# Will this change to a Trainium2 kernel pass its check?

The kernel runs 3 model parts in a row (pe, gru, lumina) on the 8 cores of one Trainium2 chip. It is written with Tile and Bass and kept as a source tree under src/, which a build step joins into one file. The check builds it, runs it in the instruction-level simulator with the race detector on, and compares the outputs with a reference. The source before the change passes.

## The change

~~~diff
--- a/src/common/norm.py
+++ b/src/common/norm.py
@@ -12,13 +12,15 @@
     k.act.after(k.act, m)
     m = k.act.mark(nc.scalar.activation(out=rstd, in_=ln, func=ACT.Exp, scale=-0.5))
     return m
-def feature_norm(k, x, x_mark, parts, c, sq, ln, rstd, chunks, n, width, eps, banks, out, gain, bias, free=None):
+def feature_norm(k, x, x_mark, parts, c, sq, ln, rstd, chunks, n, width, eps, banks, out, gain, bias, idle=None):
     nc, sb = k.nc, k.sb
     total = sums(k, parts, banks[0], n)
     mean = sb.bank(banks[0])[:, 0:n].unsqueeze(1).broadcast_to([P, chunks, n])
     k.dve.after(k.pe, total)
     k.dve.after(k.dve, x_mark)
     centred = k.dve.mark(nc.vector.scalar_tensor_tensor(out=c, in0=mean, scalar=-1.0 / width, in1=x, op0=ALU.mult, op1=ALU.add))
+    if idle:
+        idle(0)
     k.act.after(k.dve, centred)
     half = chunks // 2
     squares = []
@@ -26,13 +28,13 @@
         m = k.act.mark(nc.scalar.activation(out=sq[:, a:b], in_=c[:, a:b], func=ACT.Square))
         squares += [(sq[:, i], k.act, m) for i in range(a, b)]
     total = sums(k, squares, banks[1], n)
+    if idle:
+        idle(1)
     m = root(k, banks[1], n, total, width, eps, ln, rstd)
     k.dve.after(k.act, m)
     k.dve.after(k.dve, centred)
     m = k.dve.mark(nc.vector.tensor_mul(c, c, rstd.unsqueeze(1).broadcast_to([P, chunks, n])))
     k.dve.after(k.dve, m)
-    if free:
-        k.dve.after(*free)
     for i in range(chunks):
         inst = nc.vector.tensor_scalar(out=out[:, i], in0=c[:, i], scalar1=gain(i), scalar2=bias(i), op0=ALU.mult, op1=ALU.add)
     return k.dve.mark(inst)
--- a/src/common/vectors.py
+++ b/src/common/vectors.py
@@ -46,16 +46,13 @@
         at = COL[name][0]
         for i, src in enumerate((a, b)):
             batch.load(engine, k.sb.v_rows[at : at + 1, 64 * i : 64 * i + 64], ins[src][:].rearrange("(r p) -> r p", r=1))
-def turn(k, batch, bank, free):
+def turn(k, batch, bank):
     nc, sb = k.nc, k.sb
     n = N_ALL
     ps = sb.bank_bf(bank)[:, 0:n]
     batch.done(k.pe)
-    k.pe.after(*free)
-    m = k.pe.mark(nc.tensor.transpose(ps, sb.v_rows[0:n, :], sb.k_ident[0:n, 0:n]))
-    k.dve.after(k.pe, m)
-    m = k.dve.mark(nc.vector.tensor_copy(sb.v_cols[:, 0:n], ps))
-    k.dve.after(k.dve, m)
-    nc.vector.tensor_mul(sb.v_bols[:, :], col(k, "pe_b_o", 0, 8), col(k, "pe_ls_a", 0, 8))
-    return k.dve.mark(nc.vector.tensor_mul(sb.v_bdls[:, :], col(k, "pe_b_down", 0, 8), col(k, "pe_ls_m", 0, 8)))
+    k.act.after(k.pe, k.pe.mark(nc.tensor.transpose(ps, sb.v_rows[0:n, :], sb.k_ident[0:n, 0:n])))
+    k.pool.after(k.act, k.act.mark(nc.scalar.copy(sb.v_cols[:, 0:n], ps)))
+    nc.gpsimd.tensor_mul(sb.v_bols[:, :], col(k, "pe_b_o", 0, 8), col(k, "pe_ls_a", 0, 8))
+    return k.pool.chain(nc.gpsimd.tensor_mul(sb.v_bdls[:, :], col(k, "pe_b_down", 0, 8), col(k, "pe_ls_m", 0, 8)))
 
--- a/src/lumina/layer.py
+++ b/src/lumina/layer.py
@@ -4,23 +4,17 @@
     for key, out, in_ in load.projection_weights(k):
         k.stream.push(key, out, in_, [(k.pe, k.up_done[7])])
 def prefetch_late(k):
-    for key, out, in_ in (*load.mod_weights(k), *load.mlp_weights(k)):
+    for key, out, in_ in load.mlp_weights(k):
         k.stream.push(key, out, in_, [(k.pe, k.down_done)])
 class Beside:
     def __init__(self, k):
-        self.k, self.mark = k, None
-        self.silu = mod.condition(k)
-        self.batch, self.angles = enter.load_angles(k), None
-    def part(self, first, count):
-        self.mark = mod.columns(self.k, self.silu, first, count)
-        if first + count == 9:
-            mod.send(self.k, self.mark)
+        self.k, self.batch, self.angles = k, enter.load_angles(k), None
     def turn_angles(self, first):
         self.angles = enter.tables(self.k, self.batch, first)
         self.k.pe.after(self.k.act, self.angles)
     def calls(self, first):
         free = []
-        return [lambda: free.extend(first()), lambda: self.turn_angles(free)] + [lambda i=i: self.part(3 * i, 3) for i in range(3)]
+        return [lambda: free.extend(first()), lambda: self.turn_angles(free)]
 def heads(k, early, angles, x, y1):
     sb = k.sb
     y1.send(k, 0, 64, sb.g_y1[0:64, 0], (k.act, early()))
--- a/src/lumina/load.py
+++ b/src/lumina/load.py
@@ -9,8 +9,9 @@
     loads.append(("l_w_o1", sb.l_w_o[0:64, 1], ins["lumina_w_o"][128:192, :]))
     return loads
 def mod_weights(k):
-    src = rows(k, "lumina_w_mod")
-    return [(f"l_mod{i}", k.sb.l_w_mod[:, :, 384 * i : 384 * i + 384], src[:, :, 384 * i : 384 * i + 384]) for i in range(3)]
+    sb, src = k.sb, rows(k, "lumina_w_mod")
+    parts = ((sb.l_w_mod1, 768, 256), (sb.l_w_mod0, 0, 768), (sb.l_w_mod2, 1024, 128))
+    return [(f"l_mod{i}", dst[:, :, :], src[:, :, at : at + n]) for i, (dst, at, n) in enumerate(parts)]
 def mlp_weights(k):
     sb = k.sb
     return [(n, dst, rows(k, src)) for n, dst, src in (
--- a/src/lumina/mod.py
+++ b/src/lumina/mod.py
@@ -1,25 +1,30 @@
 from src.common import vectors
-from src.common.names import ACT, ALU, P
+from src.common.names import ACT, P
 from src.lumina.config import GAIN_A, GAIN_M, KC
 BANK = 7
 def vector(k, which, c=0, count=1):
     at = KC * which + c
     return k.sb.l_mod[:, :, :].rearrange("p r j -> p (r j)")[:, at : at + count]
-def condition(k):
+def condition(k, cols):
     nc, sb = k.nc, k.sb
     cond = vectors.col(k, "lumina_cond", 0, KC)
-    k.dve.after(k.act, k.act.mark(nc.scalar.activation(out=sb.l_th[:, :], in_=cond, func=ACT.Tanh, scale=0.5)))
-    k.dve.chain(nc.vector.scalar_tensor_tensor(out=sb.l_th[:, :], in0=sb.l_th[:, :], scalar=1.0, in1=cond, op0=ALU.add, op1=ALU.mult))
-    return k.dve.mark(nc.vector.tensor_scalar_mul(sb.l_silu[:, :], sb.l_th[:, :], 0.5))
+    k.act.after(*cols)
+    k.pool.after(*cols)
+    k.pool.after(k.act, k.act.mark(nc.scalar.activation(out=sb.l_th[:, :], in_=cond, func=ACT.Tanh, scale=0.5)))
+    k.pool.chain(nc.gpsimd.tensor_mul(sb.l_c0[:, :], sb.l_th[:, :], cond))
+    k.pool.chain(nc.gpsimd.tensor_add(sb.l_c0[:, :], sb.l_c0[:, :], cond))
+    return k.pool.mark(nc.gpsimd.tensor_scalar_mul(sb.l_silu[:, :], sb.l_c0[:, :], 0.5))
+def chunk(k, j, silu):
+    nc, sb = k.nc, k.sb
+    w, key, at = (sb.l_w_mod0, "l_mod1", j) if j < 6 else (sb.l_w_mod1, "l_mod0", j - 6) if j < 8 else (sb.l_w_mod2, "l_mod2", 0)
+    k.pe.after(k.pool, silu)
+    k.stream.wait(k.pe, key)
+    for c in range(KC):
+        inst = nc.tensor.matmul(sb.bank(BANK)[:, j : j + 1], lhsT=w[:, c, at * P : (at + 1) * P], rhs=sb.l_silu[:, c : c + 1], start=(c == 0), stop=(c == KC - 1))
+    return inst
 def columns(k, silu, first, count):
-    nc, sb = k.nc, k.sb
-    ps = sb.bank(BANK)
-    k.pe.after(k.dve, silu)
     for j in range(first, first + count):
-        if j % 3 == 0:
-            k.stream.wait(k.pe, f"l_mod{j // 3}")
-        for c in range(KC):
-            inst = nc.tensor.matmul(ps[:, j : j + 1], lhsT=sb.l_w_mod[:, c, j * P : (j + 1) * P], rhs=sb.l_silu[:, c : c + 1], start=(c == 0), stop=(c == KC - 1))
+        inst = chunk(k, j, silu)
     return k.pe.mark(inst)
 def send(k, mark):
     nc, sb = k.nc, k.sb
--- a/src/lumina/plan.py
+++ b/src/lumina/plan.py
@@ -6,16 +6,19 @@
 ROWS = (
     ("l_w_qkv", W0, (P, 12, 576), BF, "down", "l_qkv"),
     ("l_w_o", W0 + 13824, (P, 2, 1536), BF, "down", "l_wo"),
-    ("l_w_mod", W0 + 19968, (P, 12, 1152), BF, "gru", "gru"),
+    ("l_w_mod0", A0 + 29184, (P, 12, 768), BF, "wo", "wo"),
+    ("l_w_mod1", 4096, (P, 12, 256), BF, "att", "wo"),
+    ("l_w_mod2", A0 + 20736, (P, 12, 128), BF, "wo", "wo"),
     ("l_w_gate", W0 + 47616, (P, 12, 512), BF, "gru", "l_ff"),
     ("l_w_up", W0 + 59904, (P, 12, 512), BF, "gru", "l_ff"),
     ("l_w_down", W0 + 72192, (P, 4, 1536), BF, "gru", "l_down"),
-    ("l_silu", 3264, (P, 12), BF, "start", "gru"),
+    ("l_silu", 3264, (P, 12), BF, "start", "wo"),
     ("l_modown", 3296, (P, 9), F32, "start", "gru"),
     ("l_mod", 3360, (P, 8, 9), F32, "start", "end"),
     ("l_g1", 3648, (P, 12), F32, "start", "end"),
     ("l_g2", 3712, (P, 12), F32, "start", "end"),
     ("l_th", 3776, (P, 12), F32, "start", "gru"),
+    ("l_c0", 3872, (P, 12), F32, "start", "gru"),
     ("l_n", L0, (P, 768), BF, "l_in", "l_in"),
     ("l_nT", L0 + 1536, (P, 6, 32), BF, "l_in", "l_in"),
     ("l_nall", L0 + 2304, (P, 8, 6, 32), BF, "gru_out", "l_in"),
--- a/src/pe/first.py
+++ b/src/pe/first.py
@@ -43,6 +43,6 @@
         if i is not None:
             marks[i] = project.products(k, p, i, CHUNKS[i], [(k.act, n.copied[t - 1]), (k.dve, scaled)])
             project.raw(k, p, i, CHUNKS[i][3], marks[i])
-    k.norms, p.blank = n, blank(k)
+    k.norms, p.blank, p.last = n, blank(k), marks[2][2]
     return p
 
--- a/src/pe/layer.py
+++ b/src/pe/layer.py
@@ -1,8 +1,11 @@
 from src.common import consts, tables, vectors
 from src.common.lines import Batch
+from src.common.warm import warm
 from src.gru import layer as gru_layer
 from src.lumina import layer as lumina_layer
-from src.pe import attention, first, load, mlp, output
+from src.lumina import load as lumina_load
+from src.lumina import mod
+from src.pe import attention, first, load, mlp, output, project
 from src.pe.config import TILES
 class Loads:
     def __init__(self, k):
@@ -31,10 +34,20 @@
     load.own_rows(k, loads.own)
     for key, out, in_ in load.down_weights(k)[4:]:
         k.stream.push(key, out, in_, [(k.dve, k.norms.rows[TILES - 1])])
+    for key, out, in_ in lumina_load.mod_weights(k)[:1]:
+        k.stream.push(key, out, in_, [(k.pe, projected.last)])
+    k.cols = vectors.turn(k, loads.late, project.BANK_SPARE)
+    silu = mod.condition(k, (k.pool, k.cols))
     s = attention.run(k, projected)
-    cols = vectors.turn(k, loads.late, 0, s.max_ring.read[s.max_ring.count - 2])
     x_mark = output.own_transposed(k, loads.own, (2, 3), (s.max_ring.read[s.max_ring.count - 1],) * 2)
-    h2 = output.run(k, x_mark, s)
+    for key, out, in_ in lumina_load.mod_weights(k)[1:]:
+        k.stream.push(key, out, in_, [(k.dve, x_mark)])
+    def idle(i):
+        k.pe.after(k.dve, s.divided[2, 1])
+        k.mod = mod.columns(k, silu, 5 * i, 5 - i)
+        warm(k, 6, 4)
+    h2 = output.run(k, x_mark, s, idle)
+    mod.send(k, k.mod)
     tables.use(k, tables.GELU)
     act, x2_mark = mlp.up(k, h2)
     tables.use(k, tables.GATES)
--- a/src/pe/output.py
+++ b/src/pe/output.py
@@ -16,10 +16,11 @@
         k.dve.after(k.pe, k.pe.mark(inst))
         mark = k.dve.mark(nc.vector.tensor_copy(sb.pe_xT[:, 4 * half : 4 * half + 4], ps))
     return mark
-def run(k, x_mark, attention):
+def run(k, x_mark, attention, idle):
     nc, sb = k.nc, k.sb
     bias = sb.v_bols[:, :].unsqueeze(2).broadcast_to([P, KC, OWN])
     k.dve.after(k.dve, x_mark)
+    k.dve.after(k.pool, k.cols)
     for h in range(2):
         k.dve.after(k.pe, attention.weighed[2, 9, h])
     added = k.dve.mark(nc.vector.tensor_tensor(out=sb.pe_x2[:, :, :], in0=sb.pe_xT[:, :, :], in1=bias, op=ALU.add))
@@ -44,6 +45,6 @@
     k.wo_done = k.pe.n
     return norm.feature_norm(
         k, sb.pe_x2[:, :, :], read[KC - 1], parts, sb.pe_c[:, :, :], sb.pe_sq[:, :, :], sb.pe_rstd[:, 1], sb.pe_rstd[:, 0], KC, OWN, WIDTH,
-        sb.k_eps[:, 0:1], BANKS_NORM, sb.pe_h2[:, :, :], lambda i: vectors.col(k, "pe_g_m", i), lambda i: vectors.col(k, "pe_b_m", i),
+        sb.k_eps[:, 0:1], BANKS_NORM, sb.pe_h2[:, :, :], lambda i: vectors.col(k, "pe_g_m", i), lambda i: vectors.col(k, "pe_b_m", i), idle,
     )
 
~~~

## Review

The change moves the lumina modulation weights into three new tiles, moves vector turning before attention, and adds tensor engine work inside feature_norm. This read is to show how the plan file places tiles, which phases bound their lives, and which offsets A0, W0 and L0 hold.

~~~text
$ cat -n src/lumina/plan.py | sed -n '1,60p'
1	from src.common.names import BF, F32, P
2	from src.pe.plan import A0
3	W0 = 68608
4	V0 = 4096
5	L0, L1 = A0, A0 + 29184 + 18048
6	ROWS = (
7	    ("l_w_qkv", W0, (P, 12, 576), BF, "down", "l_qkv"),
8	    ("l_w_o", W0 + 13824, (P, 2, 1536), BF, "down", "l_wo"),
9	    ("l_w_mod", W0 + 19968, (P, 12, 1152), BF, "gru", "gru"),
10	    ("l_w_gate", W0 + 47616, (P, 12, 512), BF, "gru", "l_ff"),
11	    ("l_w_up", W0 + 59904, (P, 12, 512), BF, "gru", "l_ff"),
12	    ("l_w_down", W0 + 72192, (P, 4, 1536), BF, "gru", "l_down"),
13	    ("l_silu", 3264, (P, 12), BF, "start", "gru"),
14	    ("l_modown", 3296, (P, 9), F32, "start", "gru"),
15	    ("l_mod", 3360, (P, 8, 9), F32, "start", "end"),
16	    ("l_g1", 3648, (P, 12), F32, "start", "end"),
17	    ("l_g2", 3712, (P, 12), F32, "start", "end"),
18	    ("l_th", 3776, (P, 12), F32, "start", "gru"),
19	    ("l_n", L0, (P, 768), BF, "l_in", "l_in"),
20	    ("l_nT", L0 + 1536, (P, 6, 32), BF, "l_in", "l_in"),
21	    ("l_nall", L0 + 2304, (P, 8, 6, 32), BF, "gru_out", "l_in"),
22	    ("l_xT", L1, (P, 6, 32), BF, "l_in", "l_wo"),
23	    ("l_angx", W0 + 84480, (P, 8, 2, 32, 2), BF, "gru", "gru"),
24	    ("l_angn", W0 + 86528, (P, 2, 2, 32), BF, "gru", "gru"),
25	    ("l_cosT", W0 + 86784, (P, 256), BF, "gru", "l_qkv"),
26	    ("l_sinT", W0 + 87296, (P, 256), BF, "gru", "l_qkv"),
27	    ("l_recv", V0, (P, 8, 384), BF, "l_in", "l_down"),
28	    ("l_h2all", V0 + 6144, (P, 8, 12, 32), BF, "l_in", "l_ff"),
29	    ("l_hT", V0 + 12288, (P, 12, 256), BF, "l_in", "l_qkv"),
30	    ("l_sq", V0 + 18432, (P, 3, 256), BF, "l_qkv", "l_qkv"),
31	    ("l_rs", V0 + 19968, (P, 3, 256), F32, "l_qkv", "l_qkv"),
32	    ("l_ln", V0 + 23040, (P, 3, 256), F32, "l_qkv", "l_qkv"),
33	    ("l_qg", V0 + 26112, (P, 3, 256), BF, "l_qkv", "l_qkv"),
34	    ("l_t1", V0 + 27648, (P, 3, 256), BF, "l_qkv", "l_qkv"),
35	    ("l_t2", V0 + 29184, (P, 3, 256), BF, "l_qkv", "l_qkv"),
36	    ("l_qa", V0 + 30720, (P, 3, 256), BF, "l_in", "l_att"),
37	    ("l_ka", V0 + 32256, (P, 3, 256), BF, "l_in", "l_att"),
38	    ("l_va", V0 + 33792, (P, 2, 3, 128), BF, "l_in", "l_att"),
39	    ("l_PT", V0 + 35328, (P, 3, 2, 256), BF, "l_att", "l_att"),
40	    ("l_lnr", V0 + 38400, (P, 2, 256), F32, "l_att", "l_att"),
41	    ("l_rl", V0 + 40448, (P, 2, 256), F32, "l_att", "l_att"),
42	    ("l_m2", V0 + 42496, (P, 6), F32, "l_att", "l_att"),
43	    ("l_mix", V0 + 42528, (P, 2, 256), BF, "l_att", "l_wo"),
44	    ("l_send", V0 + 43552, (P, 8, 12, 32), BF, "l_wo", "l_down"),
45	    ("l_x2", V0 + 18432, (P, 12, 32), F32, "l_wo", "l_down"),
46	    ("l_x2b", V0 + 19968, (P, 12, 32), BF, "l_wo", "l_wo"),
47	    ("l_c", V0 + 20736, (P, 12, 32), F32, "l_wo", "l_wo"),
48	    ("l_sq2", V0 + 22272, (P, 12, 32), BF, "l_wo", "l_wo"),
49	    ("l_rstd", V0 + 23040, (P, 2, 32), F32, "l_wo", "l_wo"),
50	    ("l_h2", V0 + 23296, (P, 12, 32), BF, "l_wo", "l_wo"),
51	    ("l_hid", V0 + 24064, (P, 4, 256), BF, "l_ff", "l_down"),
52	    ("l_sg", V0 + 26112, (P, 2, 256), F32, "l_ff", "l_ff"),
53	    ("l_c2", V0 + 28160, (P, 12, 32), F32, "l_down", "l_down"),
54	    ("l_y", V0 + 29696, (P, 12, 32), BF, "l_down", "end"),
55	    ("l_yn", V0 + 30464, (32, 1536), BF, "l_down", "end"),
56	)
57	HEADS_USE = (
58	    "k_mats", "k_eps", "k_minus", "v_cols", "pe_y0", "g_w_o", "g_hC", "g_b_o", "g_y1", "l_mod", "l_g1", "l_g2", "l_nall", "l_hT", "l_cosT", "l_sinT",
59	    "l_sq", "l_rs", "l_ln", "l_qg", "l_t1", "l_t2", "l_qa", "l_ka", "l_va", "l_PT", "l_lnr", "l_rl", "l_m2", "l_mix", "l_send", "l_recv", "l_w_qkv",
60	    "l_w_o",
~~~

The lumina plan gives A0 by import from src/pe/plan.py and places the old l_w_mod at W0 + 19968 with life "gru"; the new tiles sit at A0 + 29184, 4096 and A0 + 20736. Which tiles of src/pe/plan.py share those bytes, and with what lives?

~~~text
$ cat -n src/pe/plan.py | sed -n '1,75p'
1	from src.common.names import BF, F32, P
2	W_QKV, W_O, W_UP, W_DN, A0 = 4096, 10240, 26624, 92160, 157696
3	X_TILES = W_DN + 45056
4	DN_HEAD = 16
5	ROWS = (
6	    ("w_qkv", W_QKV, (P, 3, 8, P), BF, "start", "qkv"),
7	    ("w_o", W_O, (P, 8, 1024), BF, "start", "wo"),
8	    ("w_up", W_UP, (P, 8, 8, 512), BF, "start", "up"),
9	    ("w_dn", W_DN, (P, DN_HEAD, 1024), BF, "start", "down"),
10	    ("w_dn_tail", W_DN + DN_HEAD * 2048, (P, 32 - DN_HEAD, 1024), BF, "att", "down"),
11	    ("pe_x", X_TILES, (P, 10, 1024), BF, "start", "qkv"),
12	    ("pe_hT", A0, (P, 8, 1280), BF, "start", "qkv"),
13	    ("pe_hn", W_DN + 32768, (P, 4, 1024), BF, "start", "qkv"),
14	    ("pe_qb", A0 + 24576, (P, 2, 512), BF, "start", "qkv"),
15	    ("pe_t1", A0 + 26624, (P, 2, 512), BF, "start", "qkv"),
16	    ("pe_t2", W_DN + 40960, (P, 2, 512), BF, "start", "qkv"),
17	    ("pe_cvb", A0 + 28672, (P, P), F32, "start", "qkv"),
18	    ("pe_qa", A0 + 29184, (P, 2, 1280), BF, "start", "att"),
19	    ("pe_ka", A0 + 34304, (P, 2, 1280), BF, "start", "att"),
20	    ("pe_va", A0 + 39424, (P, 10, 256), BF, "start", "att"),
21	    ("pe_cosT", A0 + 44544, (P, 1280), BF, "start", "qkv"),
22	    ("pe_sinT", A0 + 47104, (P, 1280), BF, "start", "qkv"),
23	    ("pe_mixall", A0 + 49664, (P, 8, 160), BF, "start", "wo"),
24	    ("v_bqkv", A0 + 53504, (1, 3, P), BF, "start", "qkv"),
25	    ("pe_angn", A0 + 52224, (P, 2, 10, 32), BF, "start", "qkv"),
26	    ("pe_angx", W_DN + 43008, (P, 8, 2, 32, 2), BF, "start", "qkv"),
27	    ("pe_PT0", A0, (P, 10, 512), BF, "att", "att"),
28	    ("pe_PT1", A0 + 10240, (P, 10, 512), BF, "att", "att"),
29	    ("pe_m2", A0 + 20480, (P, 2, 8, 2), F32, "att", "att"),
30	    ("pe_m1", A0 + 20608, (P, 2, 8), F32, "att", "att"),
31	    ("pe_ln", A0 + 20672, (P, 512), F32, "att", "att"),
32	    ("pe_rl", A0 + 22720, (P, 512), F32, "att", "att"),
33	    ("pe_mix", A0 + 24768, (P, 8, 160), BF, "att", "wo"),
34	    ("pe_xo", A0 + 44544, (P, 2, 1024), BF, "att", "att"),
35	    ("pe_xT", A0 + 52224, (P, 8, 160), BF, "att", "wo"),
36	    ("pe_x2", A0, (P, 8, 160), F32, "wo", "down"),
37	    ("pe_x2b", A0 + 5120, (P, 8, 160), BF, "wo", "wo"),
38	    ("pe_c", A0 + 7680, (P, 8, 160), F32, "wo", "wo"),
39	    ("pe_sq", A0 + 12800, (P, 8, 160), BF, "wo", "wo"),
40	    ("pe_h2", A0 + 15360, (P, 8, 160), BF, "wo", "up"),
41	    ("pe_rstd", A0 + 17920, (P, 2, 160), F32, "wo", "wo"),
42	    ("pe_hid", A0 + 29184, (P, 32, 160), BF, "up", "down"),
43	    ("pe_y0", A0 + 19200, (P, 8, 160), BF, "down", "gru_out"),
44	    ("pe_y0n", A0 + 21760, (P, 2, 1024), BF, "down", "gru"),
45	)
~~~

Tiles at A0 + 29184 through A0 + 47616 overlay pe_qa, pe_ka, pe_va, pe_cosT, pe_sinT, pe_xo and pe_hid; A0 + 20736 overlays pe_ln, pe_rl, pe_y0 and pe_y0n; 4096 overlays w_qkv. Open hazards: overwrites under late attention readers, bank sharing, and semaphore order. Which engines last read these tiles in attention?

~~~text
$ cat -n src/pe/attention.py | sed -n '1,80p'
1	from src.common import softmax, tables
2	from src.common.names import AXIS, P
3	from src.pe.config import CHUNKS, SCALE, TILES
4	PIECES = ((0, 640), (640, 640))
5	BANKS_MAX, BANKS_SCORE, BANKS_OUT = (0, 2), (4, 5), (6, 7)
6	class State:
7	    def __init__(self):
8	        self.max_ring, self.score_ring = softmax.Pass(BANKS_MAX), softmax.Pass(BANKS_SCORE)
9	        self.rows, self.max_done, self.weighed, self.divided = {}, {}, {}, {}
10	def max_units(k, s, j):
11	    sb, nc = k.sb, k.nc
12	    _, _, t0, n, _, _ = CHUNKS[j]
13	    tiles = n // P
14	    def unit(h, t, i):
15	        q = sb.pe_qa[:, h, t0 + t * P : t0 + (t + 1) * P]
16	        k0, width = PIECES[i]
17	        softmax.max_unit(k, s.max_ring, q, sb.pe_ka[:, h], k0, width, sb.pe_m2[:, j % 2, h * 4 + t, i : i + 1])
18	    def finish():
19	        k.dve.after(*s.max_ring.read[s.max_ring.count - 1])
20	        for h in range(2):
21	            m = sb.pe_m1[:, j % 2, 4 * h : 4 * h + tiles]
22	            mark = k.dve.mark(nc.vector.reduce_max(out=m, in_=sb.pe_m2[:, j % 2, 4 * h : 4 * h + tiles], axis=AXIS.X))
23	            s.rows[j, h] = softmax.max_rows(k, m, mark, tiles, s.max_ring, sb.pe_qa[64:65, h, t0 : t0 + n])
24	    units = [lambda h=h, t=t, i=i: unit(h, t, i) for h in range(2) for t in range(tiles) for i in range(2)]
25	    return units + [finish]
26	def weigh(k, s, j, beside):
27	    sb, nc = k.sb, k.nc
28	    _, _, t0, n, each, own = CHUNKS[j]
29	    probs = (sb.pe_PT0, sb.pe_PT1)
30	    units = [(t, h) for t in range(TILES) for h in range(2)]
31	    scored, beside = {}, list(beside)
32	    for i in range(len(units) + 2):
33	        if i < len(units):
34	            t, h = units[i]
35	            k.pe.after(k.act, s.rows[j, h])
36	            free = (k.pe, s.weighed.get((j - 1, t, h)))
37	            scored[i] = softmax.score_unit(k, s.score_ring, sb.pe_qa[:, h, t0 : t0 + n], sb.pe_ka[:, h, t * P : (t + 1) * P], n, SCALE, probs[h][:, t, 0:n], free)
38	        if beside:
39	            beside.pop(0)()
40	        if i >= 2:
41	            t, h = units[i - 2]
42	            if t == 0:
43	                k.pe.after(k.dve, s.divided.get((j - 1, h)))
44	            s.weighed[j, t, h] = softmax.value_unit(k, sb.bank(BANKS_OUT[h])[:, 0:n], sb.pe_va[:, t, h * P : h * P + P], probs[h][:, t, 0:n], scored[i - 2], t == 0, t == TILES - 1)
45	    for rest in beside:
46	        rest()
47	    last = TILES - 1
48	    outs = [(BANKS_OUT[h], s.weighed[j, last, h], h == 1) for h in range(2)]
49	    inverse = softmax.inverse_sums(k, outs, n, sb.pe_ln, sb.pe_rl, (k.dve, s.divided.get((j - 1, 1))))
50	    k.dve.after(k.act, inverse)
51	    for h in range(2):
52	        mine = slice(64 * h, 64 * h + 64)
53	        k.dve.after(k.pe, s.weighed[j, last, h])
54	        src = sb.bank(BANKS_OUT[h])[mine, 0:n].rearrange("p (c w) -> p c w", w=each)
55	        rec = sb.pe_rl[mine, 0:n].rearrange("p (c w) -> p c w", w=each)
56	        s.divided[j, h] = k.dve.mark(nc.vector.tensor_mul(sb.pe_mix[mine, :, own : own + each], src, rec))
57	    k.pool.after(k.dve, s.divided[j, 1])
58	    k.x.scatter(f"mix{j}", sb.pe_mixall[:, :, own : own + each], sb.pe_mix[:, :, own : own + each])
59	def run(k, p):
60	    s = State()
61	    last = len(CHUNKS) - 1
62	    for i in range(len(CHUNKS)):
63	        for which in range(2):
64	            k.pe.after(p.turns[i, which].adder, p.turns[i, which].done)
65	    k.pe.after(k.dve, p.values[last])
66	    k.pe.after(k.pool, p.blank)
67	    tables.use(k, tables.ATTENTION)
68	    for unit in max_units(k, s, 0):
69	        unit()
70	    for j in range(len(CHUNKS)):
71	        weigh(k, s, j, max_units(k, s, j + 1) if j + 1 < len(CHUNKS) else ())
72	    return s
~~~

This read of src/pe/output.py is to show the transposes of pe_xo, the banks and the order around feature_norm, where idle now runs.

~~~text
$ cat -n src/pe/output.py | sed -n '1,60p'
1	from src.common import norm, vectors
2	from src.common.names import ALU, P
3	from src.pe.config import EPS, KC, OWN, WIDTH
4	BANKS = (0, 1, 2, 3)
5	BANKS_NORM = (4, 5)
6	def own_transposed(k, batch, banks, free):
7	    nc, sb = k.nc, k.sb
8	    batch.done(k.pe)
9	    for half in range(2):
10	        ps = sb.bank_bf(banks[half])[:, 0 : 4 * OWN].rearrange("p (k t) -> p k t", k=4)
11	        k.pe.after(*free[half])
12	        for i in range(4):
13	            c = 4 * half + i
14	            nc.tensor.transpose(ps[:, i, 0:P], sb.pe_xo[:, 0, c * P : (c + 1) * P], sb.k_ident[:, :])
15	            inst = nc.tensor.transpose(ps[:, i, P:OWN], sb.pe_xo[0:32, 1, c * P : (c + 1) * P], sb.k_ident[0:32, 0:32])
16	        k.dve.after(k.pe, k.pe.mark(inst))
17	        mark = k.dve.mark(nc.vector.tensor_copy(sb.pe_xT[:, 4 * half : 4 * half + 4], ps))
18	    return mark
19	def run(k, x_mark, attention):
20	    nc, sb = k.nc, k.sb
21	    bias = sb.v_bols[:, :].unsqueeze(2).broadcast_to([P, KC, OWN])
22	    k.dve.after(k.dve, x_mark)
23	    for h in range(2):
24	        k.dve.after(k.pe, attention.weighed[2, 9, h])
25	    added = k.dve.mark(nc.vector.tensor_tensor(out=sb.pe_x2[:, :, :], in0=sb.pe_xT[:, :, :], in1=bias, op=ALU.add))
26	    for j in range(3):
27	        k.x.arrived(k.pe, f"mix{j}")
28	    for i in range(2):
29	        k.stream.wait(k.pe, f"w_o{i}")
30	    k.pe.after(k.dve, x_mark)
31	    read, parts = {}, []
32	    for m in range(KC):
33	        ps = sb.bank(BANKS[m % 4])[:, 0:OWN]
34	        k.pe.after(k.dve, read.get(m - 4))
35	        for r in range(KC):
36	            inst = nc.tensor.matmul(ps, lhsT=sb.w_o[:, r, m * P : (m + 1) * P], rhs=sb.pe_mixall[:, r], start=(r == 0), stop=(r == KC - 1))
37	        k.dve.after(k.pe, k.pe.mark(inst))
38	        k.dve.after(k.dve, added)
39	        read[m] = k.dve.mark(
40	            nc.vector.scalar_tensor_tensor(out=sb.pe_x2[:, m], in0=ps, scalar=vectors.col(k, "pe_ls_a", m), in1=sb.pe_x2[:, m], op0=ALU.mult, op1=ALU.add)
41	        )
42	        k.act.after(k.dve, read[m])
43	        parts.append((sb.pe_x2b[:, m], k.act, k.act.mark(nc.scalar.copy(sb.pe_x2b[:, m], sb.pe_x2[:, m]))))
44	    k.wo_done = k.pe.n
45	    return norm.feature_norm(
46	        k, sb.pe_x2[:, :, :], read[KC - 1], parts, sb.pe_c[:, :, :], sb.pe_sq[:, :, :], sb.pe_rstd[:, 1], sb.pe_rstd[:, 0], KC, OWN, WIDTH,
47	        sb.k_eps[:, 0:1], BANKS_NORM, sb.pe_h2[:, :, :], lambda i: vectors.col(k, "pe_g_m", i), lambda i: vectors.col(k, "pe_b_m", i),
48	    )
~~~

This read of src/pe/first.py is to show where marks[2][2] is set, which decides whether the l_mod0 load into the bytes of w_qkv waits for the last reader.

~~~text
$ cat -n src/pe/first.py | sed -n '1,60p'
1	from src.common import rope
2	from src.pe import norm, project
3	from src.pe.config import CHUNKS, TILES, columns
4	LAST = {3: 0, 7: 1, 9: 2}
5	IDLE = {1: 3, 2: 3, 3: 3, 6: 2, 7: 3, 9: 2}
6	def blank(k):
7	    nc, sb = k.nc, k.sb
8	    k.pool.chain(nc.gpsimd.memset(sb.pe_va[:, :, 64:192], 1.0))
9	    k.pool.chain(nc.gpsimd.memset(sb.pe_qa[64:128, :, :], 0.0))
10	    return k.pool.chain(nc.gpsimd.memset(sb.pe_ka[64:128, :, :], 1.0))
11	def run(k, loads):
12	    sb = k.sb
13	    n, p = norm.Norm(), project.Chunks()
14	    loads.consts.done(k.pe)
15	    jobs = [(sb.pe_angn[:, i, c[0] : c[0] + c[1]], columns(out, c)) for c in CHUNKS for i, out in enumerate((sb.pe_cosT, sb.pe_sinT))]
16	    tables = rope.Tables(sb.pe_angx, (4, 5))
17	    norm.stats(k, n, 0, loads.x[0])
18	    norm.rows(k, n, 0)
19	    norm.stats(k, n, 1, loads.x[1])
20	    norm.rows(k, n, 1)
21	    norm.scale(k, n, 0)
22	    norm.turn(k, n, 0, (0, 1), project.BANK_SPARE, 10)
23	    marks = {}
24	    for t in range(2, TILES + 4):
25	        if t < TILES:
26	            norm.stats(k, n, t, loads.x[t])
27	            norm.rows(k, n, t)
28	        if t - 1 < TILES:
29	            norm.scale(k, n, t - 1)
30	            norm.turn(k, n, t - 1, (0, 1), project.BANK_SPARE, IDLE.get(t - 1, 0))
31	        if t == 3:
32	            scaled, bias = project.fold(k, loads.qkv, loads.early)
33	            loads.angles.done(k.pool)
34	        if 3 <= t < 6:
35	            tables.add(k, *jobs[2 * t - 6])
36	            tables.add(k, *jobs[2 * t - 5])
37	        i = LAST.get(t - 3)
38	        if i is not None:
39	            k.pe.after(k.act, tables.copied[5])
40	            project.turn(k, p, i, CHUNKS[i], tables.copied[5], k.dve if i == 2 else k.pool)
41	            project.values(k, p, i, CHUNKS[i], marks[i][2], bias)
42	        i = LAST.get(t - 1)
43	        if i is not None:
44	            marks[i] = project.products(k, p, i, CHUNKS[i], [(k.act, n.copied[t - 1]), (k.dve, scaled)])
45	            project.raw(k, p, i, CHUNKS[i][3], marks[i])
46	    k.norms, p.blank = n, blank(k)
47	    return p
~~~

The meaning of marks[2][2] depends on the projection code. This read of src/pe/project.py is to show what products returns, which matrix multiplications read w_qkv, and which bank BANK_SPARE names.

~~~text
$ cat -n src/pe/project.py | sed -n '1,80p'
1	from src.common import rope
2	from src.common.names import ACT, ALU, P
3	from src.pe.config import CHUNKS, KC
4	BANK_Q, BANK_K, BANKS_TURN, BANK_V, BANK_SPARE = 2, 3, (4, 5), 6, 7
5	def fold(k, weights, early):
6	    nc, sb = k.nc, k.sb
7	    weights.done(k.pe)
8	    early.done(k.pe)
9	    ps, pv = sb.bank(BANK_Q), sb.bank(BANK_K)[:, 0:P]
10	    for i in range(2):
11	        for c in range(KC):
12	            nc.tensor.matmul(ps[:, i : i + 1], lhsT=sb.w_qkv[:, i, c], rhs=sb.v_ba[:, c : c + 1], start=(c == 0), stop=False)
13	        inst = nc.tensor.matmul(ps[:, i : i + 1], lhsT=sb.v_bqkv[:, i], rhs=sb.k_ones[0:1, 0:1], start=False, stop=True)
14	    qk = k.pe.mark(inst)
15	    for c in range(KC):
16	        nc.tensor.matmul(pv, lhsT=sb.v_ba[:, c : c + 1].broadcast_to([P, P]), rhs=sb.w_qkv[:, 2, c], start=(c == 0), stop=False)
17	    v = k.pe.mark(nc.tensor.matmul(pv, lhsT=sb.k_ones[0:1, :], rhs=sb.v_bqkv[:, 2], start=False, stop=True))
18	    early.done(k.dve)
19	    gains = k.dve.mark(nc.vector.tensor_copy(sb.v_gaf[:, :], sb.v_ga[:, :]))
20	    k.dve.after(k.pe, qk)
21	    nc.vector.tensor_copy(sb.v_cqk[:, :], ps[:, 0:2])
22	    k.act.after(k.pe, v)
23	    bias = k.act.mark(nc.scalar.copy(sb.pe_cvb[:, :], pv))
24	    k.dve.after(k.pe, v)
25	    k.dve.after(k.dve, gains)
26	    for c in range(KC):
27	        inst = nc.vector.tensor_scalar_mul(sb.w_qkv[:, :, c], sb.w_qkv[:, :, c], sb.v_gaf[:, c : c + 1])
28	    return k.dve.mark(inst), bias
29	class Chunks:
30	    def __init__(self):
31	        self.raw, self.turns, self.values = {}, {}, {}
32	def products(k, s, i, chunk, ready):
33	    nc, sb = k.nc, k.sb
34	    _, _, t0, n, _, _ = chunk
35	    for line, mark in ready:
36	        k.pe.after(line, mark)
37	    marks = []
38	    for which, bank in enumerate((BANK_Q, BANK_K)):
39	        ps = sb.bank(bank)[:, 0:n]
40	        k.pe.after(k.act, s.raw.get((i - 1, which)))
41	        for c in range(KC):
42	            inst = nc.tensor.matmul(ps, lhsT=sb.w_qkv[:, which, c], rhs=sb.pe_hT[:, c, t0 : t0 + n], start=(c == 0), stop=(c == KC - 1))
43	        marks.append(k.pe.mark(inst))
44	    ps = sb.bank(BANK_V)[:, 0:n]
45	    k.pe.after(k.dve, s.values.get(i - 1))
46	    for t in range(n // P):
47	        for c in range(KC):
48	            at = t0 + t * P
49	            inst = nc.tensor.matmul(ps[:, t * P : (t + 1) * P], lhsT=sb.pe_hT[:, c, at : at + P], rhs=sb.w_qkv[:, 2, c], start=(c == 0), stop=(c == KC - 1))
50	    marks.append(k.pe.mark(inst))
51	    return marks
52	def raw(k, s, i, n, marks):
53	    for which, bank in enumerate((BANK_Q, BANK_K)):
54	        k.act.after(k.pe, marks[which])
55	        before = s.turns.get((i - 1, which))
56	        if before:
57	            k.act.after(k.pool, before.cos)
58	        s.raw[i, which] = k.act.mark(
59	            k.nc.scalar.activation(out=k.sb.pe_qb[:, which, 0:n], in_=k.sb.bank(bank)[:, 0:n], func=ACT.Identity, bias=k.sb.v_cqk[:, which : which + 1], scale=1.0)
60	        )
61	def turn(k, s, i, chunk, tables, adder):
62	    sb = k.sb
63	    _, _, t0, n, _, _ = chunk
64	    cols = slice(t0, t0 + n)
65	    k.pool.after(k.act, tables)
66	    k.dve.after(k.act, tables)
67	    for which, dst in enumerate((sb.pe_qa, sb.pe_ka)):
68	        outs = [(slice(0, 64), dst[0:64, 0, cols]), (slice(64, 128), dst[0:64, 1, cols])]
69	        before = s.turns.get((i - 1, which))
70	        s.turns[i, which] = rope.rotate(
71	            k, sb.pe_qb[:, which, 0:n], (k.act, s.raw[i, which]), n, sb.pe_cosT[:, cols], sb.pe_sinT[:, cols], BANKS_TURN[which],
72	            (k.dve, before.sin if before else None), sb.pe_t1[:, which, 0:n], sb.pe_t2[:, which, 0:n], before, outs, adder,
73	        )
74	def values(k, s, i, chunk, mark, bias):
75	    nc, sb = k.nc, k.sb
76	    _, _, t0, n, _, _ = chunk
77	    ps = sb.bank(BANK_V)[:, 0:n].rearrange("p (t f) -> p t f", f=P)
78	    a, tiles = t0 // P, n // P
79	    k.dve.after(k.pe, mark)
80	    k.dve.after(k.act, bias)
~~~

The projection lines show that products ends with a mark after the last w_qkv read and that BANK_SPARE is 7; attention reads banks 6 and 7, output.run uses banks 0 to 5. This read of src/lumina/mod.py is to show which engine reads bank 7 in send and where l_modown goes.

~~~text
$ cat -n src/lumina/mod.py | sed -n '1,60p'
1	from src.common import vectors
2	from src.common.names import ACT, ALU, P
3	from src.lumina.config import GAIN_A, GAIN_M, KC
4	BANK = 7
5	def vector(k, which, c=0, count=1):
6	    at = KC * which + c
7	    return k.sb.l_mod[:, :, :].rearrange("p r j -> p (r j)")[:, at : at + count]
8	def condition(k):
9	    nc, sb = k.nc, k.sb
10	    cond = vectors.col(k, "lumina_cond", 0, KC)
11	    k.dve.after(k.act, k.act.mark(nc.scalar.activation(out=sb.l_th[:, :], in_=cond, func=ACT.Tanh, scale=0.5)))
12	    k.dve.chain(nc.vector.scalar_tensor_tensor(out=sb.l_th[:, :], in0=sb.l_th[:, :], scalar=1.0, in1=cond, op0=ALU.add, op1=ALU.mult))
13	    return k.dve.mark(nc.vector.tensor_scalar_mul(sb.l_silu[:, :], sb.l_th[:, :], 0.5))
14	def columns(k, silu, first, count):
15	    nc, sb = k.nc, k.sb
16	    ps = sb.bank(BANK)
17	    k.pe.after(k.dve, silu)
18	    for j in range(first, first + count):
19	        if j % 3 == 0:
20	            k.stream.wait(k.pe, f"l_mod{j // 3}")
21	        for c in range(KC):
22	            inst = nc.tensor.matmul(ps[:, j : j + 1], lhsT=sb.l_w_mod[:, c, j * P : (j + 1) * P], rhs=sb.l_silu[:, c : c + 1], start=(c == 0), stop=(c == KC - 1))
23	    return k.pe.mark(inst)
24	def send(k, mark):
25	    nc, sb = k.nc, k.sb
26	    k.dve.after(k.pe, mark)
27	    k.pool.after(k.dve, k.dve.mark(nc.vector.tensor_add(sb.l_modown[:, :], sb.bank(BANK)[:, 0:9], vectors.col(k, "lumina_b_mod", 0, 9))))
28	    k.x.gather("mod", sb.l_mod[:, :, :], sb.l_modown[:, :])
29	def gains(k):
30	    nc, sb = k.nc, k.sb
31	    k.x.arrived(k.dve, "mod")
32	    nc.vector.tensor_scalar_add(sb.l_g1[:, :], vector(k, GAIN_A, 0, KC), 1.0)
33	    return k.dve.mark(nc.vector.tensor_scalar_add(sb.l_g2[:, :], vector(k, GAIN_M, 0, KC), 1.0))
~~~

This read of src/pe/mlp.py is to show which banks mlp.up and mlp.down write, and behind which waits, since the change leaves the modulation result in bank 7 just before them.

~~~text
$ cat -n src/pe/mlp.py | sed -n '1,60p'
1	from src.common import vectors
2	from src.common.names import ACT, ALU, P
3	from src.pe.config import HIDDEN, KC, OWN
4	from src.pe.plan import DN_HEAD
5	HC = HIDDEN // P
6	BANKS = (0, 1, 2, 3, 6, 7, 4, 5)
7	BANKS_ROWS = (4, 7)
8	def up(k, ready):
9	    nc, sb = k.nc, k.sb
10	    act = {}
11	    k.pe.after(k.dve, ready)
12	    for j in range(HC):
13	        ps = sb.bank(BANKS[j % 8])[:, 0:OWN]
14	        if j % 4 == 0:
15	            k.stream.wait(k.pe, f"w_up{j // 4}")
16	        k.pe.after(k.act, act.get(j - 8))
17	        for c in range(KC):
18	            inst = nc.tensor.matmul(ps, lhsT=sb.w_up[:, j // 4, c, (j % 4) * P : (j % 4 + 1) * P], rhs=sb.pe_h2[:, c], start=(c == 0), stop=(c == KC - 1))
19	        k.act.after(k.pe, k.pe.mark(inst))
20	        act[j] = k.act.mark(nc.scalar.activation(out=sb.pe_hid[:, j], in_=ps, func=ACT.Gelu_apprx_tanh, bias=vectors.col(k, "pe_b_up", j), scale=1.0))
21	        if j % 4 == 3:
22	            k.up_done[j // 4] = k.pe.n
23	    bias = sb.v_bdls[:, :].unsqueeze(2).broadcast_to([P, KC, OWN])
24	    k.dve.after(k.dve, ready)
25	    return act, k.dve.mark(nc.vector.tensor_tensor(out=sb.pe_x2[:, :, :], in0=sb.pe_x2[:, :, :], in1=bias, op=ALU.add))
26	def down(k, act, x2_mark, follow):
27	    nc, sb = k.nc, k.sb
28	    y = {}
29	    for m in range(KC):
30	        ps = sb.bank(BANKS[m % 4])[:, 0:OWN]
31	        k.pe.after(k.act, act[24 + m % 4])
32	        k.pe.after(k.dve, y.get(m - 4))
33	        for j in range(HC):
34	            if m == 0:
35	                k.pe.after(k.act, act[j])
36	                if j % 4 == 0:
37	                    k.stream.wait(k.pe, f"w_dn{j // 4}")
38	            w = sb.w_dn[:, j] if j < DN_HEAD else sb.w_dn_tail[:, j - DN_HEAD]
39	            inst = nc.tensor.matmul(ps, lhsT=w[:, m * P : (m + 1) * P], rhs=sb.pe_hid[:, j], start=(j == 0), stop=(j == HC - 1))
40	        k.dve.after(k.pe, k.pe.mark(inst))
41	        k.dve.after(k.dve, x2_mark)
42	        y[m] = k.dve.mark(
43	            nc.vector.scalar_tensor_tensor(out=sb.pe_y0[:, m], in0=ps, scalar=vectors.col(k, "pe_ls_m", m), in1=sb.pe_x2[:, m], op0=ALU.mult, op1=ALU.add)
44	        )
45	        follow(m, y[m])
46	    k.down_done = k.pe.n
47	    return y
48	def rows(k, y):
49	    nc, sb = k.nc, k.sb
50	    a, b = sb.bank_bf(BANKS_ROWS[0]), sb.bank_bf(BANKS_ROWS[1])[0:32]
51	    for m in range(KC):
52	        k.pe.after(k.dve, y[m])
53	        nc.tensor.transpose(a[:, m * P : (m + 1) * P], sb.pe_y0[:, m, 0:P], sb.k_ident[:, :])
54	        inst = nc.tensor.transpose(b[:, m * P : (m + 1) * P], sb.pe_y0[:, m, P:OWN], sb.k_ident[:, :])
55	    turned = k.pe.mark(inst)
56	    k.act.after(k.pe, turned)
57	    k.dve.after(k.pe, turned)
58	    wide = k.act.mark(nc.scalar.copy(sb.pe_y0n[:, 0], a))
59	    return wide, k.dve.mark(nc.vector.tensor_copy(sb.pe_y0n[0:32, 1], b))
~~~

In src/lumina/mod.py line 27 the vector engine reads bank 7, and src/pe/mlp.py lines 11 to 18 write bank 7 at j=5 behind waits for ready and for the w_up loads (line 15): a hazard. This read of src/common/lines.py is to show what mark, chain and after do, and so whether the write of bank 7 in mlp.up is ordered after the vector read in mod.send.

~~~text
$ cat -n src/common/lines.py | sed -n '1,40p'
1	class Line:
2	    def __init__(self, tc, engine, name):
3	        self.e, self.name = engine, name
4	        self.sem = tc.alloc_semaphore(f"line_{name}")
5	        self.n = 0
6	        self.seen = {}
7	    def mark(self, inst):
8	        inst.then_inc(self.sem, 1)
9	        self.n += 1
10	        return self.n
11	    def chain(self, inst):
12	        value = self.mark(inst)
13	        self.after(self, value)
14	        return value
15	    def after(self, line, value):
16	        if value and self.seen.get(line.name, 0) < value:
17	            self.e.wait_ge(line.sem, value)
18	            self.seen[line.name] = value
19	class Batch:
20	    def __init__(self, tc, name):
21	        self.name, self.sem, self.n = name, tc.alloc_semaphore(f"batch_{name}"), 0
22	    def load(self, engine, out, in_):
23	        engine.dma_start(out=out, in_=in_).then_inc(self.sem, 16)
24	        self.n += 16
25	        return self
26	    def done(self, line):
27	        if line.seen.get(self.name, 0) < self.n:
28	            line.e.wait_ge(self.sem, self.n)
29	            line.seen[self.name] = self.n
~~~

Softmax holds the waits that let the attention values write bank 7 after the new copy by the scalar engine. This read of src/common/softmax.py is to show which mark value_unit waits for before its first write.

~~~text
$ cat -n src/common/softmax.py | sed -n '1,65p'
1	from src.common.names import ACT, AXIS, P
2	class Pass:
3	    def __init__(self, banks):
4	        self.banks, self.count, self.written, self.read = banks, 0, {}, {}
5	    def take(self, k):
6	        u = self.count
7	        self.count += 1
8	        if u >= len(self.banks):
9	            k.pe.after(*self.read[u - len(self.banks)])
10	        return u, self.banks[u % len(self.banks)]
11	def max_unit(k, ring, q, keys, k0, n, out):
12	    nc = k.nc
13	    u, bank = ring.take(k)
14	    ps = k.sb.bank(bank, 2)
15	    for at in range(0, n, 512):
16	        m = min(512, n - at)
17	        inst = nc.tensor.matmul(ps[:, at : at + m], lhsT=q, rhs=keys[:, k0 + at : k0 + at + m], start=True, stop=True)
18	    ring.written[u] = k.pe.mark(inst)
19	    k.dve.after(k.pe, ring.written[u])
20	    ring.read[u] = (k.dve, k.dve.mark(nc.vector.reduce_max(out=out, in_=ps[:, 0:n], axis=AXIS.X)))
21	def max_rows(k, m, mark, count, ring, q_row):
22	    nc = k.nc
23	    u, bank = ring.take(k)
24	    ps = k.sb.bank(bank)[64:65, 0 : count * P]
25	    k.pe.after(k.dve, mark)
26	    for i in range(count):
27	        inst = nc.tensor.matmul(ps[:, i * P : (i + 1) * P], lhsT=m[:, i : i + 1], rhs=k.sb.k_minus[:, :], start=True, stop=True)
28	    ring.written[u] = k.pe.mark(inst)
29	    k.act.after(k.pe, ring.written[u])
30	    ring.read[u] = (k.act, k.act.mark(nc.scalar.copy(q_row, ps)))
31	    return ring.read[u][1]
32	def score_unit(k, ring, q, keys, n, scale, probs, probs_free):
33	    nc = k.nc
34	    u, bank = ring.take(k)
35	    ps = k.sb.bank(bank)[:, 0:n]
36	    ring.written[u] = k.pe.mark(nc.tensor.matmul(ps, lhsT=keys, rhs=q, start=True, stop=True))
37	    k.act.after(k.pe, ring.written[u])
38	    k.act.after(*probs_free)
39	    ring.read[u] = (k.act, k.act.mark(nc.scalar.activation(out=probs, in_=ps, func=ACT.Exp, scale=scale)))
40	    return ring.read[u][1]
41	def value_unit(k, out, values, probs, probs_mark, first, last):
42	    k.pe.after(k.act, probs_mark)
43	    return k.pe.mark(k.nc.tensor.matmul(out, lhsT=values, rhs=probs, start=first, stop=last))
44	def inverse_sums(k, outs, n, lns, recips, free):
45	    nc, sb = k.nc, k.sb
46	    k.act.after(*free)
47	    for bank, mark, odd in outs:
48	        mine, sums = (slice(64, 128), slice(0, 64)) if odd else (slice(0, 64), slice(64, 128))
49	        k.act.after(k.pe, mark)
50	        inst = nc.scalar.activation(out=lns[mine, 0:n], in_=sb.bank(bank)[sums, 0:n], func=ACT.Ln)
51	    rows = slice(0, 128) if len(outs) == 2 else mine
52	    k.act.after(k.act, k.act.mark(inst))
53	    return k.act.mark(nc.scalar.activation(out=recips[rows, 0:n], in_=lns[rows, 0:n], func=ACT.Exp, scale=-1.0))
~~~

What the norm sums wait for is needed to place bank 7 against the ready mark. This read of src/common/norm.py is to show whether any tensor engine wait after h2 could carry the order behind the vector read in mod.send.

~~~text
$ cat -n src/common/norm.py | sed -n '1,40p'
1	from src.common.names import ACT, ALU, P
2	def sums(k, parts, bank, n):
3	    ps = k.sb.bank(bank)[:, 0:n]
4	    for i, (part, line, mark) in enumerate(parts):
5	        k.pe.after(line, mark)
6	        inst = k.nc.tensor.matmul(ps, lhsT=k.sb.k_ones[:, :], rhs=part, start=(i == 0), stop=(i == len(parts) - 1))
7	    return k.pe.mark(inst)
8	def root(k, bank, n, mark, width, eps, ln, rstd):
9	    nc = k.nc
10	    k.act.after(k.pe, mark)
11	    m = k.act.mark(nc.scalar.activation(out=ln, in_=k.sb.bank(bank)[:, 0:n], func=ACT.Ln, scale=1.0 / width, bias=eps))
12	    k.act.after(k.act, m)
13	    m = k.act.mark(nc.scalar.activation(out=rstd, in_=ln, func=ACT.Exp, scale=-0.5))
14	    return m
15	def feature_norm(k, x, x_mark, parts, c, sq, ln, rstd, chunks, n, width, eps, banks, out, gain, bias, free=None):
16	    nc, sb = k.nc, k.sb
17	    total = sums(k, parts, banks[0], n)
18	    mean = sb.bank(banks[0])[:, 0:n].unsqueeze(1).broadcast_to([P, chunks, n])
19	    k.dve.after(k.pe, total)
20	    k.dve.after(k.dve, x_mark)
21	    centred = k.dve.mark(nc.vector.scalar_tensor_tensor(out=c, in0=mean, scalar=-1.0 / width, in1=x, op0=ALU.mult, op1=ALU.add))
22	    k.act.after(k.dve, centred)
23	    half = chunks // 2
24	    squares = []
25	    for a, b in ((0, half), (half, chunks)):
26	        m = k.act.mark(nc.scalar.activation(out=sq[:, a:b], in_=c[:, a:b], func=ACT.Square))
27	        squares += [(sq[:, i], k.act, m) for i in range(a, b)]
28	    total = sums(k, squares, banks[1], n)
29	    m = root(k, banks[1], n, total, width, eps, ln, rstd)
30	    k.dve.after(k.act, m)
31	    k.dve.after(k.dve, centred)
32	    m = k.dve.mark(nc.vector.tensor_mul(c, c, rstd.unsqueeze(1).broadcast_to([P, chunks, n])))
33	    k.dve.after(k.dve, m)
34	    if free:
35	        k.dve.after(*free)
36	    for i in range(chunks):
37	        inst = nc.vector.tensor_scalar(out=out[:, i], in0=c[:, i], scalar1=gain(i), scalar2=bias(i), op0=ALU.mult, op1=ALU.add)
38	    return k.dve.mark(inst)
~~~

The norm lines show no tensor wait after h2, so bank 7 stays open between mod.send and mlp.up. A hazard stays unclosed on the lines read: the vector read of bank 7 in mod.send against the write of bank 7 at j=5 in mlp.up. Does the check on the changed kernel report it?

## Verdict

1. The change computes the modulation columns inside the first feature_norm and calls mod.send between output.run and mlp.up.
2. Heaviest risk: mod.BANK is 7. In send the vector engine's tensor_add reads bank 7, issued after the h2 mark that feature_norm returns. In mlp.up, BANKS[5] is 7; its matrix multiplication waits for that h2 mark; act.get(-3) is None. No line read makes the tensor engine wait for the later tensor_add. Before, columns and send were called from Beside, after mlp.down. The read and write are now unordered: a PSUM race, even if the read likely finishes first.
3. w_qkv bytes: l_mod0 waits for marks[2][2], set after the last product. Closed.
4. l_w_mod0 and l_w_mod2 wait for x_mark, after the transposes of pe_xo and the last division. Closed.
5. Bank 7 in attention: value_unit waits for a scalar exp issued after the scalar copy; idle waits for divided[2, 1]. Closed.
6. Keys l_mod0 to l_mod2 match their tiles in chunk. Closed.
7. Open: Tanh before the attention table load and the shorter calls list in the GRU steps; both weigh less.

Forecast: data race.

## The check

~~~text
tile_stack_pe_gru_lumina.py: 44 modules, 1661 lines
E   concourse.bass_interp.WorkerRaceCondition: Worker process crashed during simulation: 1 (exit code 1), 2 (exit code 1), 3 (exit code 1), 4 (exit code 1), 5 (exit code 1), 6 (exit code 1), 7 (exit code 1), 8 (exit code 1)
E   Worker 1 raised bass_rust.PsumBankConflict: PSUM bank conflict (core 0): PE WRITE(psum_banks) and the earlier DVE READ(psum_banks) both use PSUM bank 7, partitions 0-31, and nothing orders them: the earlier instruction is DVE instruction #140 and engine PE is only synchronized with DVE instructions through #139. Two engines may not access one 2048-byte PSUM bank within the same 32-partition quadrant at the same time, reads included and whether or not their bytes overlap (here partitions 0-127 on DVE and 0-127 on PE): the bank is one single-ported RAM per partition and the hardware does not arbitrate. On trn2 the NEFF runs to completion and NRT reports TRAINIUM_NC_ERROR_TYPE_PSUM_COLLISION (NRT_EXEC_COMPLETED_WITH_ERR, code 1004), a colliding read can return corrupted data and a colliding Activation or DVE write is mostly dropped; measured for every pairing of a PE write, an Activation read or write and a DVE read or write in one block, clean across quadrants and across banks. Order the two with a semaphore wait, or put them on different banks. (neuron-cc's scheduler fences such p
E   Prior Instruction I-1809 : DVE TensorTensor wait:S[line_pe]>=214 out=[dt.float32@timed_kernel/l_modown_181_set:[[9, 128], [1, 9]]] in=[dt.float32@psum_banks_set+3584:[[4096, 128], [1, 9]], dt.float32@timed_kernel/v_cols_106_set+80:[[128, 128], [1, 9]]] op=AluOpType.add  update:S[line_dve]++1 layer=timed_kernel
E   Current Instruction I-1865 :  PE Matmult out=[dt.float32@psum_banks_set+3584:[[4096, 128], [1, 160]]] in=[dt.bfloat16@timed_kernel/pe_h2_150_set:[[1280, 128], [1, 160]], dt.bfloat16@timed_kernel/w_up_118_set+4224:[[32768, 128], [1, 128]]] start_tensor_calc=True stop_tensor_calc=False tile_size=(128, 128) tile_position=(0, 0)  layer=timed_kernel
E   Prior READ AP: PhysicalAccessPattern(ap=[[4096, 128], [1, 9]], offset=3584, dtype=dt.float32, dynamic_ap_info=None, memref='psum_banks', memsetref='psum_banks_set', shape_register=None, bass_ap=None)
E   Current WRITE AP: PhysicalAccessPattern(ap=[[4096, 128], [1, 160]], offset=3584, dtype=dt.float32, dynamic_ap_info=None, memref='psum_banks', memsetref='psum_banks_set', shape_register=None, bass_ap=None)
E   Prior Instruction Traceback:
E     File "test_sim_stack_pe_gru_lumina.py", line 1161, in test_tile_stack_pe_gru_lumina
E       _rtest()
E     File "test_sim_stack_pe_gru_lumina.py", line 867, in test_tile_stack_pe_gru_lumina
E       _ret = tile_stack_pe_gru_lumina_kernel(tc, ins, outs)
E     File "src/main.py:35, in tile_stack_pe_gru_lumina_kernel
E       schedule__run(k)
E     File "src/schedule.py:12, in schedule__run
E       y, entry = pe_layer__run(k)
E     File "src/pe/layer.py:50, in pe_layer__run
E       lumina_mod__send(k, k.mod)
E     File "src/lumina/mod.py:32, in lumina_mod__send
E       k.pool.after(k.dve, k.dve.mark(nc.vector.tensor_add(sb.l_modown[:, :], sb.bank(lumina_mod__BANK)[:, 0:9], common_vectors__col(k, "lumina_b_mod", 0, 9))))
E   Current Instruction Traceback:
E     File "test_sim_stack_pe_gru_lumina.py", line 1161, in test_tile_stack_pe_gru_lumina
E       _rtest()
E     File "test_sim_stack_pe_gru_lumina.py", line 867, in test_tile_stack_pe_gru_lumina
E       _ret = tile_stack_pe_gru_lumina_kernel(tc, ins, outs)
E     File "src/main.py:35, in tile_stack_pe_gru_lumina_kernel
E       schedule__run(k)
E     File "src/schedule.py:12, in schedule__run
E       y, entry = pe_layer__run(k)
E     File "src/pe/layer.py:52, in pe_layer__run
E       act, x2_mark = pe_mlp__up(k, h2)
E     File "src/pe/mlp.py:18, in pe_mlp__up
E       inst = nc.tensor.matmul(ps, lhsT=sb.w_up[:, j // 4, c, (j % 4) * common_names__P : (j % 4 + 1) * common_names__P], rhs=sb.pe_h2[:, c], start=(c == 0), stop=(c == pe_config__KC - 1))
E   (The other workers' errors are in this exception's `raised`, and on stderr.)
1 failed
~~~

## Finding the cause

The run confirmed the unordered read of bank 7 by the vector engine in src/lumina/mod.py line 32 and the write by the tensor engine in src/pe/mlp.py line 18. How does src/gru/steps.py consume the shorter between list left by the change?

~~~text
$ grep -rnE 'between|BANKS|bank\(|k\.pe\.after' src/gru
src/gru/output.py:6:    ps = sb.bank(bank, 2)[0:n]
src/gru/output.py:8:        k.pe.after(line, mark)
src/gru/output.py:9:    k.pe.after(k.dve, g.compact[first + steps - 1])
src/gru/layer.py:25:def run(k, entry, between=()):
src/gru/layer.py:27:    steps.run(k, g, entry.spread, entry.last, between)
src/gru/state.py:18:        k.pe.after(line, mark)
src/gru/steps.py:4:BANKS_A, BANKS_B = (0, 1), (2, 3)
src/gru/steps.py:26:    k.pe.after(k.dve, g.mul_n.get(s - 2))
src/gru/steps.py:27:    products(k, sb.g_xT[:, :, s], sb.g_w_in, "r", sb.bank(BANKS_A[s % 2]), True, sb.g_b_in[:, :])
src/gru/steps.py:30:    k.pe.after(k.act, g.sig_z.get(s - 2))
src/gru/steps.py:31:    return products(k, sb.g_xT[:, :, s], sb.g_w_in, "z n", sb.bank(BANKS_B[s % 2]), True, sb.g_b_in[:, :])
src/gru/steps.py:36:    g.copied[s] = k.act.mark(k.nc.scalar.copy(sb.g_xn[:, s % 2], sb.bank(BANKS_B[s % 2])[:, EACH : 2 * EACH]))
src/gru/steps.py:39:    k.pe.after(k.act, g.heads[s])
src/gru/steps.py:40:    k.pe.after(k.dve, g.tails[s])
src/gru/steps.py:41:    first = products(k, h, sb.g_w_back, "r n", sb.bank(BANKS_A[s % 2]), False)
src/gru/steps.py:42:    k.pe.after(k.act, g.copied[s])
src/gru/steps.py:43:    return first, products(k, h, sb.g_w_back, "z", sb.bank(BANKS_B[s % 2]), False)
src/gru/steps.py:46:    a, b = sb.bank(BANKS_A[s % 2]), sb.bank(BANKS_B[s % 2])
src/gru/steps.py:74:def run(k, g, spread, y_last, between):
src/gru/steps.py:77:    k.pe.after(k.dve, spread)
src/gru/steps.py:78:    k.pe.after(k.dve, y_last)
src/gru/steps.py:87:        if s < len(between):
src/gru/steps.py:88:            between[s]()
~~~

This read of src/lumina/mod.py is to show send, so that the mark of tensor_add can be handed to the tensor engine.

~~~text
$ cat -n src/lumina/mod.py | sed -n '1,40p'
1	from src.common import vectors
2	from src.common.names import ACT, P
3	from src.lumina.config import GAIN_A, GAIN_M, KC
4	BANK = 7
5	def vector(k, which, c=0, count=1):
6	    at = KC * which + c
7	    return k.sb.l_mod[:, :, :].rearrange("p r j -> p (r j)")[:, at : at + count]
8	def condition(k, cols):
9	    nc, sb = k.nc, k.sb
10	    cond = vectors.col(k, "lumina_cond", 0, KC)
11	    k.act.after(*cols)
12	    k.pool.after(*cols)
13	    k.pool.after(k.act, k.act.mark(nc.scalar.activation(out=sb.l_th[:, :], in_=cond, func=ACT.Tanh, scale=0.5)))
14	    k.pool.chain(nc.gpsimd.tensor_mul(sb.l_c0[:, :], sb.l_th[:, :], cond))
15	    k.pool.chain(nc.gpsimd.tensor_add(sb.l_c0[:, :], sb.l_c0[:, :], cond))
16	    return k.pool.mark(nc.gpsimd.tensor_scalar_mul(sb.l_silu[:, :], sb.l_c0[:, :], 0.5))
17	def chunk(k, j, silu):
18	    nc, sb = k.nc, k.sb
19	    w, key, at = (sb.l_w_mod0, "l_mod1", j) if j < 6 else (sb.l_w_mod1, "l_mod0", j - 6) if j < 8 else (sb.l_w_mod2, "l_mod2", 0)
20	    k.pe.after(k.pool, silu)
21	    k.stream.wait(k.pe, key)
22	    for c in range(KC):
23	        inst = nc.tensor.matmul(sb.bank(BANK)[:, j : j + 1], lhsT=w[:, c, at * P : (at + 1) * P], rhs=sb.l_silu[:, c : c + 1], start=(c == 0), stop=(c == KC - 1))
24	    return inst
25	def columns(k, silu, first, count):
26	    for j in range(first, first + count):
27	        inst = chunk(k, j, silu)
28	    return k.pe.mark(inst)
29	def send(k, mark):
30	    nc, sb = k.nc, k.sb
31	    k.dve.after(k.pe, mark)
32	    k.pool.after(k.dve, k.dve.mark(nc.vector.tensor_add(sb.l_modown[:, :], sb.bank(BANK)[:, 0:9], vectors.col(k, "lumina_b_mod", 0, 9))))
33	    k.x.gather("mod", sb.l_mod[:, :, :], sb.l_modown[:, :])
34	def gains(k):
35	    nc, sb = k.nc, k.sb
36	    k.x.arrived(k.dve, "mod")
37	    nc.vector.tensor_scalar_add(sb.l_g1[:, :], vector(k, GAIN_A, 0, KC), 1.0)
38	    return k.dve.mark(nc.vector.tensor_scalar_add(sb.l_g2[:, :], vector(k, GAIN_M, 0, KC), 1.0))
~~~

The between list is taken only as far as it reaches (src/gru/steps.py lines 87 and 88), so its shorter form blocks nothing, and src/lumina/mod.py line 32 hands the mark of tensor_add to the pool engine alone. Does the check pass once the tensor engine waits for that mark too?

The message names PSUM bank 7: the vector TensorTensor in src/lumina/mod.py line 32 reads columns 0 to 8, and the tensor engine's Matmult in src/pe/mlp.py line 18 writes columns 0 to 159 at j=5, since BANKS[5] is 7. The reader is vector instruction 140, while the tensor engine is synchronized through 139. The wait at mlp.up line 11 takes the h2 mark, which feature_norm sets before mod.send issues the addition; act.get(-3) is None, so it adds no wait. Line 32 gives the addition's mark to the pool engine, not to the tensor engine. The change set this off with mod.send(k, k.mod) in src/pe/layer.py, placed between output.run and mlp.up; earlier, send was called from Beside, after mlp.down.

~~~diff
--- a/src/lumina/mod.py
+++ b/src/lumina/mod.py
@@ -29,7 +29,9 @@
 def send(k, mark):
     nc, sb = k.nc, k.sb
     k.dve.after(k.pe, mark)
-    k.pool.after(k.dve, k.dve.mark(nc.vector.tensor_add(sb.l_modown[:, :], sb.bank(BANK)[:, 0:9], vectors.col(k, "lumina_b_mod", 0, 9))))
+    added = k.dve.mark(nc.vector.tensor_add(sb.l_modown[:, :], sb.bank(BANK)[:, 0:9], vectors.col(k, "lumina_b_mod", 0, 9)))
+    k.pool.after(k.dve, added)
+    k.pe.after(k.dve, added)
     k.x.gather("mod", sb.l_mod[:, :, :], sb.l_modown[:, :])
 def gains(k):
     nc, sb = k.nc, k.sb
~~~

The check likely passes: the tensor engine waits for the addition's mark before the first matrix multiplication of mlp.up, so the bank 7 read precedes the write at j=5. No cycle is expected, because the addition waits for modulation columns already issued on the tensor engine. The modulation work stays in the norm.

~~~text
tile_stack_pe_gru_lumina.py: 44 modules, 1663 lines
E   concourse.bass_interp.WorkerRaceCondition: Worker process crashed during simulation: 1 (exit code 1), 3 (exit code 1), 7 (exit code 1)
E   Worker 1 raised bass_rust.RaceCondition: Multi-core race on timed_kernel/l_nall_189: prior op issued by core 0, current op issued by core 1 (detected on core 0)
E   WRITE(timed_kernel/l_nall_189) without proper synchronization with prior op READ(timed_kernel/pe_x2_146) which is core 0 DVE instruction #153, but this WRITE is only synchronized with core 0 DVE instructions through #140.
E   Prior Instruction I-2435 : DVE TensorScalarPtr wait:S[line_pe]>=253 out=[dt.bfloat16@timed_kernel/pe_y0_153_set+640:[[1280, 128], [1, 160]]] in=[dt.float32@psum_banks_set:[[4096, 128], [1, 160]], dt.float32@timed_kernel/v_cols_106_set+44:[[128, 128], [1, 1]], dt.float32@timed_kernel/pe_x2_146_set+640:[[1280, 128], [1, 160]]] op0=AluOpType.mult reverse0=False op1=AluOpType.add reverse1=False apply_transpose=False is_tensor_scalar_addr=False is_scalar_tensor_tensor=True is_tensor_tensor_scan=False negate_second_output=False  update:S[line_dve]++1 layer=timed_kernel
E   Current Instruction I-3500 :  PL RemoteDMABroadcastHostgenTriggerAnt wait:S[came_mod]>=16 out=[dt.bfloat16@timed_kernel/l_nall_189_set:[[1536, 128], [1, 1536]]] in=[dt.bfloat16@timed_kernel/l_nT_188_set:[[192, 128], [1, 192]]] contiguous_bytes=384 remote_sem=137 remote_sem_name=came_nall local_sem_update=SyncUpdate(sync_type='semaphore', id=112, ant_name='exchange_left', update_mode='sem-add-imm', update_value=16, update_reg=None) src_stride_d=0 src_stride_i=262144 src_stride_j=0 dst_stride_s=384 dst_stride_i=262144 dst_stride_j=0 dim_i=128 dim_j=1 dst_shared=False cce=0 cce_dtype=0 replica_group_size=8 port_peer_only=False  layer=timed_kernel
E   Prior READ AP: PhysicalAccessPattern(ap=[[1280, 128], [1, 160]], offset=640, dtype=dt.float32, dynamic_ap_info=None, memref='timed_kernel/pe_x2_146', memsetref='timed_kernel/pe_x2_146_set', shape_register=None, bass_ap=None)
E   Current WRITE AP: PhysicalAccessPattern(ap=[[1536, 128], [1, 192]], offset=192, dtype=dt.bfloat16, dynamic_ap_info=None, memref='timed_kernel/l_nall_189', memsetref='timed_kernel/l_nall_189_set', shape_register=None, bass_ap=None)
E   Shadow view of prior READ:844
E   Shadow view of current WRITE:2006
E   Prior Instruction Traceback:
E     File "test_sim_stack_pe_gru_lumina.py", line 1161, in test_tile_stack_pe_gru_lumina
E       _rtest()
E     File "test_sim_stack_pe_gru_lumina.py", line 867, in test_tile_stack_pe_gru_lumina
E       _ret = tile_stack_pe_gru_lumina_kernel(tc, ins, outs)
E     File "src/main.py:35, in tile_stack_pe_gru_lumina_kernel
E       schedule__run(k)
E     File "src/schedule.py:12, in schedule__run
E       y, entry = pe_layer__run(k)
E     File "src/pe/layer.py:59, in pe_layer__run
E       return pe_mlp__down(k, act, x2_mark, entry.chunk), entry
E     File "src/pe/mlp.py:43, in pe_mlp__down
E       nc.vector.scalar_tensor_tensor(out=sb.pe_y0[:, m], in0=ps, scalar=common_vectors__col(k, "pe_ls_m", m), in1=sb.pe_x2[:, m], op0=common_names__ALU.mult, op1=common_names__ALU.add)
E   Current Instruction Traceback:
E     File "test_sim_stack_pe_gru_lumina.py", line 1161, in test_tile_stack_pe_gru_lumina
E       _rtest()
E     File "test_sim_stack_pe_gru_lumina.py", line 867, in test_tile_stack_pe_gru_lumina
E       _ret = tile_stack_pe_gru_lumina_kernel(tc, ins, outs)
E     File "src/main.py:35, in tile_stack_pe_gru_lumina_kernel
E       schedule__run(k)
E     File "src/schedule.py:21, in schedule__run
E       x = lumina_enter__norm_and_send(k, g, late)
E     File "src/lumina/enter.py:34, in lumina_enter__norm_and_send
E       k.x.gather("nall", sb.l_nall[:, :, :, :].rearrange("p r c t -> p r (c t)"), sb.l_nT[:, :, :].rearrange("p c t -> p (c t)"), (k.pool, "mod"))
E     File "src/common/exchange.py:15, in gather
E       return self.send(key, dst, src, behind, repeat="R p f -> S p R f")
E     File "src/common/exchange.py:10, in send
E       self.nc.gpsimd.remote_dma_broadcast_einops(dst, src, sem, self.left, **pattern)
E     File "concourse/bass.py", line 830, in remote_dma_broadcast_einops
E   (The other workers' errors are in this exception's `raised`, and on stderr.)
1 failed
~~~

The bank 7 report is gone; the new one says that the nall write from core 1 reaches the pe_x2 bytes on core 0 without order after mlp.down, its guard being the arrival of mod. Which other exchanges exist in src/, and behind which arrivals?

~~~text
$ grep -rnE '\.gather\(|\.scatter\(|arrived\(|departed\(|\.send\(|class Rows|remote_dma' src
src/pe/output.py:28:        k.x.arrived(k.pe, f"mix{j}")
src/pe/layer.py:50:    mod.send(k, k.mod)
src/pe/layer.py:55:        k.x.departed(line, k.x.sent)
src/pe/attention.py:58:    k.x.scatter(f"mix{j}", sb.pe_mixall[:, :, own : own + each], sb.pe_mix[:, :, own : own + each])
src/schedule.py:17:            y0.send(k, 0, 128, sb.pe_y0n[:, 0], (k.act, wide))
src/schedule.py:18:            y0.send(k, 128, 32, sb.pe_y0n[0:32, 1], (k.dve, narrow))
src/schedule.py:22:        y1.send(k, 64, 32, sb.g_y1[0:32, 1], (k.act, late))
src/schedule.py:23:        y0.arrived(k, k.sp)
src/schedule.py:27:        y1.arrived(k, k.sp)
src/schedule.py:31:        y2.send(k, 0, 32, sb.l_yn[:, :], (k.act, rows))
src/schedule.py:32:        k.x.departed(k.pool, k.x.sent)
src/schedule.py:33:        y2.arrived(k, k.sp)
src/common/results.py:2:class Rows:
src/common/results.py:9:        k.x.send(key, self.buf[:, at : at + n, :], src, repeat="R p f -> S R p f")
src/common/results.py:11:    def arrived(self, k, line):
src/common/results.py:13:            k.x.arrived(line, key)
src/common/exchange.py:8:            self.arrived(*behind)
src/common/exchange.py:10:        self.nc.gpsimd.remote_dma_broadcast_einops(dst, src, sem, self.left, **pattern)
src/common/exchange.py:11:        self.sent += self.nc.gpsimd.remote_dma_broadcast_local_sem_inc
src/common/exchange.py:15:        return self.send(key, dst, src, behind, repeat="R p f -> S p R f")
src/common/exchange.py:17:        return self.send(key, dst, src, behind, rearrange="R p S f -> S p R f")
src/common/exchange.py:18:    def arrived(self, line, key):
src/common/exchange.py:23:    def departed(self, line, sent):
src/lumina/reduce.py:6:    k.x.departed(line, free)
src/lumina/reduce.py:11:    k.x.scatter(key, k.sb.l_recv[:, :, :], k.sb.l_send[:, :, :, :].rearrange("p s m t -> p s (m t)"), (k.pool, behind))
src/lumina/reduce.py:14:    k.x.arrived(k.pe, key)
src/lumina/output.py:39:    k.x.gather("h2", sb.l_h2all[:, :, :, :].rearrange("p r c t -> p r (c t)"), sb.l_h2[:, :, :].rearrange("p c t -> p (c t)"), (k.pool, "att"))
src/lumina/layer.py:20:    y1.send(k, 0, 64, sb.g_y1[0:64, 0], (k.act, early()))
src/lumina/mlp.py:8:    k.x.arrived(k.pe, "h2")
src/lumina/mod.py:35:    k.x.gather("mod", sb.l_mod[:, :, :], sb.l_modown[:, :])
src/lumina/mod.py:38:    k.x.arrived(k.dve, "mod")
src/lumina/enter.py:34:    k.x.gather("nall", sb.l_nall[:, :, :, :].rearrange("p r c t -> p r (c t)"), sb.l_nT[:, :, :].rearrange("p c t -> p (c t)"), (k.pool, "mod"))
src/lumina/enter.py:57:    k.x.arrived(k.dve, "nall")
~~~

This read of src/lumina/enter.py is to show norm_and_send with the nall gather, and what has arrived at the pool engine before it.

~~~text
$ cat -n src/lumina/enter.py | sed -n '1,66p'
1	from src.common import consts, rope
2	from src.common.lines import Batch
3	from src.common.names import ALU, P
4	from src.lumina import load, mod
5	from src.lumina.config import EPS, KC, SHIFT_A, XC
6	BANK_X, BANK_N, BANKS_ANGLES = 5, 6, (4, 7)
7	def turn(k, rows, mark, bank, out, copier):
8	    ps = k.sb.bank_bf(bank)[:, 0 : XC * 32]
9	    k.pe.after(*mark)
10	    for c in range(XC):
11	        inst = k.nc.tensor.transpose(ps[:, c * 32 : (c + 1) * 32], rows[:, c * P : (c + 1) * P], k.sb.k_ident[0:32, 0:32])
12	    copier.after(k.pe, k.pe.mark(inst))
13	    copy = k.nc.scalar.copy if copier is k.act else k.nc.vector.tensor_copy
14	    return copier.mark(copy(out.rearrange("p c t -> p (c t)"), ps))
15	def norm_and_send(k, g, rows_mark):
16	    nc, sb = k.nc, k.sb
17	    y = sb.g_y1[0:32, 1]
18	    k.dve.after(k.act, rows_mark)
19	    for i in range(2):
20	        inst = nc.vector.bn_stats(sb.v_st[0:32, 0, i], y[:, 384 * i : 384 * i + 384])
21	    k.dve.chain(inst)
22	    stats = k.dve.mark(nc.vector.bn_aggr(sb.v_mv[0:32, 0], sb.v_st[0:32, 0].rearrange("p a b -> p (a b)")))
23	    rs = sb.v_rs[0:32, 0:1]
24	    k.pool.after(k.dve, stats)
25	    k.pool.chain(nc.gpsimd.tensor_scalar_add(rs, sb.v_mv[0:32, 0, 1:2], EPS))
26	    root = k.pool.mark(consts.inverse_root(k, rs, 1, 32))
27	    k.dve.after(k.pool, root)
28	    k.dve.after(k.dve, stats)
29	    n = k.dve.mark(nc.vector.tensor_scalar(out=sb.l_n[0:32, :], in0=y, scalar1=sb.v_mv[0:32, 0, 0:1], scalar2=rs, op0=ALU.subtract, op1=ALU.mult))
30	    k.pe.after(k.act, g.heads[6])
31	    k.pe.after(k.dve, g.tails[6])
32	    x = turn(k, y, (k.act, rows_mark), BANK_X, sb.l_xT[:, :, :], k.act)
33	    k.pool.after(k.dve, turn(k, sb.l_n[0:32, :], (k.dve, n), BANK_N, sb.l_nT[:, :, :], k.dve))
34	    k.x.gather("nall", sb.l_nall[:, :, :, :].rearrange("p r c t -> p r (c t)"), sb.l_nT[:, :, :].rearrange("p c t -> p (c t)"), (k.pool, "mod"))
35	    return x
36	def load_angles(k):
37	    batch = Batch(k.tc, "l_angles")
38	    k.pool.after(k.pe, k.down_done)
39	    load.angles(k, batch)
40	    return batch
41	def tables(k, batch, free):
42	    sb = k.sb
43	    for line, mark in free:
44	        k.pe.after(line, mark)
45	    batch.done(k.pool)
46	    tables = rope.Tables(sb.l_angx, BANKS_ANGLES)
47	    for i, out in enumerate((sb.l_cosT, sb.l_sinT)):
48	        tables.add(k, sb.l_angn[:, i], out[:, :].rearrange("p (c s b) -> p s c b", s=2, b=16))
49	    return tables.copied[1]
50	def blank(k):
51	    nc, sb = k.nc, k.sb
52	    nc.vector.memset(sb.l_qa[64:128, :, :], 0.0)
53	    nc.vector.memset(sb.l_ka[64:128, :, :], 1.0)
54	    return k.dve.mark(nc.vector.memset(sb.l_va[:, :, :, :], 1.0))
55	def spread(k, gains):
56	    nc, sb = k.nc, k.sb
57	    k.x.arrived(k.dve, "nall")
58	    k.dve.after(k.dve, gains)
59	    marks = []
60	    for c in range(KC):
61	        src = sb.l_nall[:, :, c % XC]
62	        dst = sb.l_hT[:, c].rearrange("p (r t) -> p r t", t=32)
63	        marks.append(k.dve.mark(nc.vector.tensor_scalar(out=dst, in0=src, scalar1=sb.l_g1[:, c : c + 1], scalar2=mod.vector(k, SHIFT_A, c), op0=ALU.mult, op1=ALU.add)))
64	    return marks
~~~

Whether a GRU exchange could stand in for mod depends on the step code. This read of src/gru/steps.py is to show whether the GRU steps hold an exchange call.

~~~text
$ cat -n src/gru/steps.py | sed -n '1,80p'
1	from src.common.names import ACT, ALU
2	from src.gru import state
3	from src.gru.config import EACH, GROUPS, KC, STEPS
4	BANKS_A, BANKS_B = (0, 1), (2, 3)
5	GATES = {"r": slice(0, 1), "z": slice(1, 2), "r n": slice(0, 3, 2), "z n": slice(1, 3)}
6	class Steps:
7	    def __init__(self):
8	        self.sig_z, self.mul_n, self.copied, self.turned, self.heads, self.tails = {}, {}, {}, {}, {}, {}
9	        self.new, self.compact = {}, {}
10	def products(k, lhs, w, gates, out, start, bias=None):
11	    nc, cols = k.nc, GATES[gates]
12	    n = EACH * len(range(3)[cols])
13	    for c in range(KC):
14	        by_gate = w[:, c].rearrange("p (g n) -> p g n", g=3)
15	        for j in range(GROUPS):
16	            rhs = by_gate[:, cols, EACH * j : EACH * (j + 1)]
17	            inst = nc.tensor.matmul(out[32 * j : 32 * j + 32, 0:n], lhsT=lhs[:, c], rhs=rhs, start=start and c == 0, stop=c == KC - 1, skip_group_check=True)
18	    if bias is not None:
19	        by_gate = bias.rearrange("p (g n) -> p g n", g=3)
20	        for j in range(GROUPS):
21	            rhs = by_gate[:, cols, EACH * j : EACH * (j + 1)]
22	            inst = nc.tensor.matmul(out[32 * j : 32 * j + 32, 0:n], lhsT=k.sb.k_ones[0:1, 0:32], rhs=rhs, start=False, stop=True, skip_group_check=True)
23	    return k.pe.mark(inst)
24	def input_r(k, g, s):
25	    sb = k.sb
26	    k.pe.after(k.dve, g.mul_n.get(s - 2))
27	    products(k, sb.g_xT[:, :, s], sb.g_w_in, "r", sb.bank(BANKS_A[s % 2]), True, sb.g_b_in[:, :])
28	def input_zn(k, g, s):
29	    sb = k.sb
30	    k.pe.after(k.act, g.sig_z.get(s - 2))
31	    return products(k, sb.g_xT[:, :, s], sb.g_w_in, "z n", sb.bank(BANKS_B[s % 2]), True, sb.g_b_in[:, :])
32	def keep_xn(k, g, s, mark):
33	    sb = k.sb
34	    k.act.after(k.pe, mark)
35	    k.act.after(k.dve, g.new.get(s - 2))
36	    g.copied[s] = k.act.mark(k.nc.scalar.copy(sb.g_xn[:, s % 2], sb.bank(BANKS_B[s % 2])[:, EACH : 2 * EACH]))
37	def state_part(k, g, s):
38	    sb, h = k.sb, k.sb.g_hT[:, :, s]
39	    k.pe.after(k.act, g.heads[s])
40	    k.pe.after(k.dve, g.tails[s])
41	    first = products(k, h, sb.g_w_back, "r n", sb.bank(BANKS_A[s % 2]), False)
42	    k.pe.after(k.act, g.copied[s])
43	    return first, products(k, h, sb.g_w_back, "z", sb.bank(BANKS_B[s % 2]), False)
44	def gates(k, g, s, marks):
45	    nc, sb = k.nc, k.sb
46	    a, b = sb.bank(BANKS_A[s % 2]), sb.bank(BANKS_B[s % 2])
47	    old = sb.g_h[:, s % 2]
48	    k.act.after(k.pe, marks[0])
49	    sig_r = k.act.mark(nc.scalar.activation(out=sb.g_r[:, :], in_=a[:, 0:EACH], func=ACT.Sigmoid))
50	    k.act.after(k.pe, marks[1])
51	    k.act.after(k.dve, g.new.get(s - 1))
52	    g.sig_z[s] = k.act.mark(nc.scalar.activation(out=sb.g_z[:, :], in_=b[:, 0:EACH], func=ACT.Sigmoid))
53	    k.dve.after(k.act, sig_r)
54	    g.mul_n[s] = k.dve.chain(nc.vector.tensor_mul(sb.g_t[:, :], sb.g_r[:, :], a[:, EACH : 2 * EACH]))
55	    k.act.after(k.dve, k.dve.mark(nc.vector.tensor_add(sb.g_t[:, :], sb.g_t[:, :], sb.g_xn[:, s % 2])))
56	    tanh = k.act.mark(nc.scalar.activation(out=sb.g_n[:, :], in_=sb.g_t[:, :], func=ACT.Tanh))
57	    k.dve.after(k.act, tanh)
58	    k.dve.chain(nc.vector.tensor_sub(sb.g_u[:, :], old, sb.g_n[:, :]))
59	    k.dve.after(k.act, g.sig_z[s])
60	    k.dve.chain(nc.vector.tensor_mul(sb.g_u[:, :], sb.g_u[:, :], sb.g_z[:, :]))
61	    k.dve.after(k.pe, g.turned[s])
62	    return k.dve.mark(nc.vector.tensor_add(sb.g_hb[:, :], sb.g_n[:, :], sb.g_u[:, :]))
63	def keep_state(k, g, s):
64	    sb = k.sb
65	    g.new[s] = k.dve.mark(k.nc.vector.tensor_add(sb.g_h[:, (s + 1) % 2], sb.g_n[:, :], sb.g_u[:, :]))
66	    k.act.after(k.dve, g.new[s])
67	    k.dve.after(k.dve, g.new[s])
68	def first_state(k, g, small):
69	    small.done(k.dve)
70	    small.done(k.pe)
71	    first = k.dve.mark(k.nc.vector.tensor_copy(k.sb.g_h[:, 0], k.sb.g_hb[:, :]))
72	    g.turned[0], g.heads[0], g.tails[0] = state.turn(k, 0, [])
73	    k.dve.after(k.dve, first)
74	def run(k, g, spread, y_last, between):
75	    for i in range(2):
76	        k.stream.wait(k.pe, f"g_w_in{i}")
77	    k.pe.after(k.dve, spread)
78	    k.pe.after(k.dve, y_last)
79	    input_r(k, g, 0)
80	    keep_xn(k, g, 0, input_zn(k, g, 0))
~~~

The nall gather at src/lumina/enter.py line 34 names the arrival of mod at the pool engine as its guard, after line 33's wait for the vector engine's copy into l_nT, and the GRU step lines printed so far show no exchange call. Under which keys does Rows.send in src/common/results.py send y0, and what does the pool engine wait for first?

~~~text
$ cat -n src/common/results.py | sed -n '1,30p'
1	from src.common.names import BF, CORES
2	class Rows:
3	    def __init__(self, k, name, rows, width):
4	        self.name, self.pieces = name, []
5	        self.buf = k.nc.dram_tensor(f"rows_{name}", [CORES, rows, width], BF)
6	    def send(self, k, at, n, src, ready):
7	        key = f"{self.name}_{at}"
8	        k.pool.after(*ready)
9	        k.x.send(key, self.buf[:, at : at + n, :], src, repeat="R p f -> S R p f")
10	        self.pieces.append(key)
11	    def arrived(self, k, line):
12	        for key in self.pieces:
13	            k.x.arrived(line, key)
14	        line.e.clobber_nop([line.e.lower_ap(self.buf[:, :, :])])
15	    def store(self, k, out, blocks, first):
16	        n = CORES * 16
17	        dst = out[first * n : (first + blocks) * n, :].rearrange("(i c b) d -> c i (b d)", c=CORES, b=16)
18	        src = self.buf[:, 16 * first : 16 * (first + blocks), :].rearrange("c (i b) d -> c i (b d)", b=16)
19	        k.nc.sync.dma_start(out=dst, in_=src)
~~~

This read of src/gru/steps.py lines 80 to 110 is to show at which step the y0 sends run through between, and so whether they are issued ahead of the nall gather.

~~~text
$ cat -n src/gru/steps.py | sed -n '80,110p'
80	    keep_xn(k, g, 0, input_zn(k, g, 0))
81	    for i in range(8):
82	        k.stream.wait(k.pe, f"g_w_back{i}")
83	    for s in range(STEPS):
84	        ready = gates(k, g, s, state_part(k, g, s))
85	        if s + 1 < STEPS:
86	            mark = input_zn(k, g, s + 1)
87	        if s < len(between):
88	            between[s]()
89	        g.turned[s + 1], g.heads[s + 1], g.tails[s + 1] = state.turn(k, s + 1, [(k.dve, ready)])
90	        keep_state(k, g, s)
91	        if s + 1 < STEPS:
92	            input_r(k, g, s + 1)
93	            keep_xn(k, g, s + 1, mark)
94	        g.compact[s] = state.compact(k, g, s)
95	    return g
~~~

The y0 pieces travel under y0_0 and y0_128 (src/common/results.py line 7), sent at step 0 of the GRU; y0_128 waits for the vector mark narrow, set after every y[m] had been waited for in mlp.rows. Does the check pass once the pool engine also waits for y0_128 before nall?

The second message names a multi-core race: core 1's nall gather (src/lumina/enter.py line 34) writes into core 0's l_nall, which starts at A0 + 2304, inside the bytes of pe_x2 (A0 to A0 + 5120), while core 0's vector instruction 153 in src/pe/mlp.py line 43 reads pe_x2; core 1 knows core 0 only through 140. The guard is the arrival of mod. Before, mod was sent from Beside after mlp.down, so its arrival from each core proved the pe_x2 reads done. The change's mod.send(k, k.mod) in src/pe/layer.py sends it before mlp.up, and instruction 140 is its addition, so the arrival proves nothing of mlp.down. The y0_128 send follows the narrow copy, which comes after those reads.

~~~diff
--- a/src/lumina/enter.py
+++ b/src/lumina/enter.py
@@ -31,6 +31,7 @@
     k.pe.after(k.dve, g.tails[6])
     x = turn(k, y, (k.act, rows_mark), BANK_X, sb.l_xT[:, :, :], k.act)
     k.pool.after(k.dve, turn(k, sb.l_n[0:32, :], (k.dve, n), BANK_N, sb.l_nT[:, :, :], k.dve))
+    k.x.arrived(k.pool, "y0_128")
     k.x.gather("nall", sb.l_nall[:, :, :, :].rearrange("p r c t -> p r (c t)"), sb.l_nT[:, :, :].rearrange("p c t -> p (c t)"), (k.pool, "mod"))
     return x
 def load_angles(k):
~~~

The check likely passes: the arrival of y0_128 from each core carries its vector order past the last pe_x2 read in mlp.down before any nall write. No deadlock is expected, since y0_128 is sent at GRU step 0, ahead of nall on the pool queue of each core.

~~~text
tile_stack_pe_gru_lumina.py: 44 modules, 1664 lines
Relative error of output 0 in the simulator: 2.944e-03
Relative error of output 1 in the simulator: 3.911e-03
Relative error of output 2 in the simulator: 4.379e-03
1 passed
~~~

The fix was run again with one part left out at a time (lines of the changed kernel):
- src/lumina/enter.py:34: needed; without it: E   concourse.bass_interp.WorkerRaceCondition: Worker process crashed during simulation: 5 (exit code 1)
- src/lumina/mod.py:32: needed; without it: E   concourse.bass_interp.WorkerRaceCondition: Worker process crashed during simulation: 1 (exit code 1), 2 (exit code 1), 3 (exit code 1), 4 (exit code 1), 5 (exit code 1), 6 (exit code 1), 7 (exit c

## Why

The change moved mod.send ahead of mlp.up. Its addition then read PSUM bank 7 on the vector engine, and nothing made the tensor engine wait for it before mlp.up wrote that bank at j=5: PsumBankConflict. A tensor engine wait for the addition's mark removed that report. The next run raised RaceCondition: nall writes l_nall over bytes of pe_x2, and the early mod no longer proved mlp.down's reads done. With a pool wait for y0_128 as well the check passed; leaving out either wait failed again, though those lines do not name the race.

The first try slipped in expecting a pass from the bank 7 wait alone; nall also relied on mod being sent after mlp.down.

Here nall held behind an arrival sent after mlp.down (mod before the change, y0_128 in the passing version) and raced when the early mod was its only arrival guard.

Read before the verdict: src/lumina/plan.py:1-60, src/pe/plan.py:1-75, src/pe/attention.py:1-80, src/pe/output.py:1-60, src/pe/first.py:1-60, src/pe/project.py:1-80, src/lumina/mod.py:1-60, src/pe/mlp.py:1-60, src/common/lines.py:1-40, src/common/softmax.py:1-65, src/common/norm.py:1-40.
